# Will this change to a Trainium2 kernel pass its check?

The kernel runs 3 model parts in a row (persimmon, moonl, qwen317) on the 8 cores of one Trainium2 chip. It is written with Tile and Bass and kept as a source tree under src/, which a build step joins into one file. The check builds it, runs it in the instruction-level simulator with the race detector on, and compares the outputs with a reference. The source before the change passes.

## The change

~~~diff
--- a/src/persimmon/opening.py
+++ b/src/persimmon/opening.py
@@ -47,6 +47,8 @@
         self.full[t] = project(self.job, t, self.flipped[t], *self.banks(t), range(4 * i, 4 * i + 4))
     def begin(self, t):
         self.sets[t] = self.rotation.begin(t, self.full[t], *self.banks(t))
+    def measure(self, t):
+        self.rotation.measure(self.sets[t])
     def finish(self, t):
         self.rotation.finish(self.sets[t])
     def flip(self, t, bank):
@@ -58,9 +60,11 @@
         self.begin(0)
         self.all(1)
         self.arrange(1)
+        self.measure(0)
         self.begin(1)
         self.finish(0)
         self.all(2)
+        self.measure(1)
         self.begin(2)
         self.finish(1)
         self.flip(0, 7)
--- a/src/persimmon/program.py
+++ b/src/persimmon/program.py
@@ -26,15 +26,17 @@
                 step()
                 if i == 0:
                     first.flip(t - 2, 7)
+                    first.measure(t - 1)
                 if i == 1:
                     first.finish(t - 1)
             first.begin(t)
         projected(first.full[5])
         step()
         first.flip(4, 7)
+        first.measure(5)
+        step()
         step()
         first.finish(5)
-        step()
         step()
         first.flip(5, 7)
         first.close()
--- a/src/persimmon/rotate.py
+++ b/src/persimmon/rotate.py
@@ -69,16 +69,19 @@
         both = s.turned[:, :, : 2 * TURN]
         s.summed = job.G.tick(pool.tensor_tensor(both, both, s.crossed[:], Op.add))
         return s
+    def measure(self, s):
+        job, dve = self.job, self.job.dve
+        sums, scale = s.sums[:, :8], s.sums[:, 8:]
+        job.touch(s.sums, s.squares)
+        hold(dve, s.squared)
+        s.reduced = job.V.tick(dve.tensor_reduce(sums, s.squares[:], AX.X, Op.add))
+        s.measured = inverse_root(job, scale, sums, 1.0 / HEAD, EPS, s.reduced)
     def finish(self, s):
         job, dve = self.job, self.job.dve
-        sums, scale = s.sums[:, :8], s.sums[:, 8:]
-        job.touch(s.sums, s.qkr, s.squares, s.turned)
-        hold(dve, s.squared)
-        s.reduced = job.V.tick(dve.tensor_reduce(sums, s.squares[:], AX.X, Op.add))
-        ready = inverse_root(job, scale, sums, 1.0 / HEAD, EPS, s.reduced)
-        hold(dve, ready, s.summed, s.flipped)
+        job.touch(s.sums, s.qkr, s.turned)
+        hold(dve, s.measured, s.summed, s.flipped)
         out = s.qkr[:].rearrange("p (h e) -> p h e", h=8)
-        spread = scale.unsqueeze(2).broadcast_to([128, 8, HEAD])
+        spread = s.sums[:, 8:].unsqueeze(2).broadcast_to([128, 8, HEAD])
         s.ready = job.V.tick(dve.tensor_tensor(out, s.turned[:], spread, Op.mult))
     def flip(self, t, s, bank):
         job, m, pe = self.job, self.job.mem, self.job.pe
~~~

## Review

The diff splits a measure step out of finish in rotate.py and calls it earlier in opening.py and program.py. This look asks how rotate.py declares the tiles sums, squares, qkr and turned, and which handles and waits order their use.

~~~text
$ cat -n src/persimmon/rotate.py | sed -n '1,80p'
1	from concourse import mybir
2	from src.common.norms import inverse_root
3	from src.common.order import Ring, hold
4	from src.persimmon.config import EPS, HEAD, SCALE, TILES, TURN
5	Op, Act = mybir.AluOpType, mybir.ActivationFunctionType
6	AX = mybir.AxisListType
7	PARTS = ((slice(0, TURN), slice(TURN, 2 * TURN), -1.0), (slice(TURN, 2 * TURN), slice(0, TURN), 1.0))
8	def spread_rows(job, landed, angles_landed, banks):
9	    m, pe = job.mem, job.pe
10	    job.touch(m.ones, m.small_rows, m.qkv_bias, m.head_gain, *(b.pair for b in banks))
11	    job.ones_ready = job.V.tick(job.dve.memset(m.ones[:], 1.0))
12	    hold(pe, job.ones_ready, landed)
13	    pe.matmul(banks[0].f32, m.ones[:1, :], m.small_rows[:, :512], start=True, stop=True)
14	    full = job.P.tick(pe.matmul(banks[1].f32[:, :384], m.ones[:1, :], m.small_rows[:, 512:], start=True, stop=True))
15	    hold(job.dve, full)
16	    banks[0].free = job.V.tick(job.dve.tensor_copy(m.qkv_bias[:, :512], banks[0].f32))
17	    hold(job.act, full)
18	    job.act.activation(m.qkv_bias[:, 512:], banks[1].f32[:, :256], Act.Copy)
19	    gains = m.head_gain[:].rearrange("p j e -> p (j e)")
20	    banks[1].free = job.A.tick(job.act.activation(gains, banks[1].f32[:, 256:384], Act.Copy))
21	    job.spread_marks = [banks[0].free, banks[1].free]
22	    job.angles_landed = angles_landed
23	def tables(job):
24	    m, pool, G = job.mem, job.pool, job.G
25	    job.touch(m.turn_a, m.turn_b, m.angles, m.head_gain)
26	    hold(pool, *job.spread_marks, job.angles_landed)
27	    cos, sin = m.angles[:, 0], m.angles[:, 1]
28	    for j, scale in ((0, SCALE), (1, 1.0)):
29	        every = lambda cut: m.head_gain[:, j, cut].unsqueeze(1).broadcast_to([128, TILES, cut.stop - cut.start])
30	        rest = slice(2 * TURN, HEAD)
31	        for to, other, sign in PARTS:
32	            pool.tensor_tensor(m.turn_a[:, :, j, to], cos, every(to), Op.mult)
33	            last = G.tick(pool.tensor_tensor(m.turn_b[:, :, j, to], sin, every(other), Op.mult))
34	            hold(pool, last)
35	            last = G.tick(pool.tensor_scalar(m.turn_b[:, :, j, to], m.turn_b[:, :, j, to], sign * scale, None, Op.mult))
36	        last = G.tick(pool.tensor_copy(m.turn_a[:, :, j, rest], every(rest)))
37	        if scale != 1.0:
38	            hold(pool, last)
39	            last = G.tick(pool.tensor_scalar(m.turn_a[:, :, j, :], m.turn_a[:, :, j, :], scale, None, Op.mult))
40	    job.turn_ready = last
41	class Scratch:
42	    def __init__(self, m, i):
43	        self.qk, self.turned, self.squares = (getattr(m, f"{n}{i}") for n in ("qk", "turned", "squares"))
44	        self.crossed, self.qkr, self.sums = (getattr(m, f"{n}{i}") for n in ("crossed", "qkr", "qk_sums"))
45	        self.squared = self.reduced = self.summed = self.flipped = self.ready = None
46	class Rotation:
47	    def __init__(self, job):
48	        self.job, self.sets = job, Ring([Scratch(job.mem, i) for i in range(2)])
49	    def begin(self, t, full, qk_bank, v_bank):
50	        job, m, s = self.job, self.job.mem, self.sets.next()
51	        dve, act, pool = job.dve, job.act, job.pool
52	        job.touch(m.qkv_bias, m.v, m.turn_a, m.turn_b, qk_bank.pair, v_bank.pair)
53	        job.touch(s.qk, s.turned, s.squares, s.crossed)
54	        hold(dve, full, s.squared, s.summed, *job.spread_marks)
55	        flat = s.qk[:].rearrange("p h e -> p (h e)")
56	        qk = qk_bank.free = job.V.tick(dve.tensor_tensor(flat, qk_bank.f32, m.qkv_bias[:, :512], Op.add))
57	        hold(act, qk, s.reduced)
58	        s.squared = job.A.tick(act.activation(s.squares[:], s.qk[:], Act.Square))
59	        v_bank.free = job.V.tick(dve.tensor_tensor(m.v[:, t, :], v_bank.f32[:, :256], m.qkv_bias[:, 512:], Op.add))
60	        job.v_marks[t] = v_bank.free
61	        four = lambda ap: ap.rearrange("p (j h) e -> p j h e", j=2)
62	        spread = lambda ap: ap.unsqueeze(2).broadcast_to([128, 2, 4, ap.shape[-1]])
63	        hold(pool, qk, job.turn_ready, s.ready)
64	        turned = job.G.tick(pool.tensor_tensor(four(s.turned[:]), four(s.qk[:]), spread(m.turn_a[:, t]), Op.mult))
65	        for to, other, _ in PARTS:
66	            crossed = four(s.crossed[:, :, to])
67	            last = job.G.tick(pool.tensor_tensor(crossed, four(s.qk[:, :, other]), spread(m.turn_b[:, t, :, to]), Op.mult))
68	        hold(pool, turned, last)
69	        both = s.turned[:, :, : 2 * TURN]
70	        s.summed = job.G.tick(pool.tensor_tensor(both, both, s.crossed[:], Op.add))
71	        return s
72	    def finish(self, s):
73	        job, dve = self.job, self.job.dve
74	        sums, scale = s.sums[:, :8], s.sums[:, 8:]
75	        job.touch(s.sums, s.qkr, s.squares, s.turned)
76	        hold(dve, s.squared)
77	        s.reduced = job.V.tick(dve.tensor_reduce(sums, s.squares[:], AX.X, Op.add))
78	        ready = inverse_root(job, scale, sums, 1.0 / HEAD, EPS, s.reduced)
79	        hold(dve, ready, s.summed, s.flipped)
80	        out = s.qkr[:].rearrange("p (h e) -> p h e", h=8)
~~~

rotate.py lines 41 to 78 show two Scratch sets in a Ring, with begin waiting on s.squared, s.summed, s.reduced and s.ready of the same set. This look asks what flip waits on after line 80 and what it writes to s.flipped.

~~~text
$ cat -n src/persimmon/rotate.py | sed -n '80,130p'
80	        out = s.qkr[:].rearrange("p (h e) -> p h e", h=8)
81	        spread = scale.unsqueeze(2).broadcast_to([128, 8, HEAD])
82	        s.ready = job.V.tick(dve.tensor_tensor(out, s.turned[:], spread, Op.mult))
83	    def flip(self, t, s, bank):
84	        job, m, pe = self.job, self.job.mem, self.job.pe
85	        job.touch(m.qkT, m.table16, bank.pair, s.qkr)
86	        hold(pe, s.ready, bank.free)
87	        for j in range(4):
88	            last = pe.transpose(bank.b16[:, 128 * j : 128 * j + 128], s.qkr[:, 128 * j : 128 * j + 128], job.ident)
89	        s.flipped = job.P.tick(last)
90	        hold(job.act, s.flipped)
91	        src = bank.b16[:, :512].rearrange("p (j i) -> p j i", j=4)
92	        bank.free = job.A.tick(job.act.activation(m.qkT[:, :, 128 * t : 128 * t + 128], src, Act.Copy))
93	        job.qkT_marks[t] = bank.free
~~~

This look asks in which order opening.py calls begin, finish and flip for the first tiles, and what it puts between them.

~~~text
$ cat -n src/persimmon/opening.py | sed -n '1,80p'
1	from src.common import norms, tables
2	from src.common.stream import Batch
3	from src.persimmon import norm_in, plan
4	from src.persimmon.qkv import project
5	from src.persimmon.rotate import Rotation, spread_rows
6	from src.persimmon.rotate import tables as turn_tables
7	class Opening:
8	    def __init__(self, job):
9	        m = self.mem = job.mem
10	        self.job = job
11	        job.touch(m.rows0, m.rows1)
12	        batches = [Batch(job, engine, f"own_rows{half}") for half, engine in enumerate((job.sp, job.act))]
13	        for j in range(3):
14	            for half, batch in enumerate(batches):
15	                plan.load_own_rows(job, half, j, batch)
16	        self.own = [[b.landed()] for b in batches]
17	        plan.load_inputs(job)
18	        tables.load(job)
19	        self.rows, self.angles = Batch(job, job.act, "rows_landed"), Batch(job, job.act, "angles_landed")
20	        plan.load_rows(job, self.rows, self.angles)
21	        job.act.preload_act_table_set("natural_log_exp_and_others")
22	        norms.constants(job)
23	        job.v_marks, job.qkT_marks = [None] * 6, [None] * 6
24	        self.rotation, self.sets, self.full, self.flipped = Rotation(job), {}, {}, {}
25	    def norm(self, half):
26	        job, m = self.job, self.mem
27	        normed = norm_in.norm_half(job, half, self.own[half])
28	        if not half:
29	            tables.cast(job)
30	            norm_in.columns(job)
31	        job.pe_ready = job.tables_ready
32	        norm_in.flip_half(job, half, normed, m.banks[4:6] if half else m.banks[6:8])
33	    def spread(self, vectors):
34	        tables.vectors(self.job, vectors)
35	        spread_rows(self.job, self.rows.landed(), self.angles.landed(), self.mem.banks[6:8])
36	        turn_tables(self.job)
37	    def arrange(self, half):
38	        marks = norm_in.arrange(self.job, half)
39	        if half:
40	            plan.load_weights(self.job, marks[-2:])
41	        self.flipped.update(dict.fromkeys(range(3 * half, 3 * half + 3), marks))
42	    def banks(self, t):
43	        return (self.mem.banks[t], self.mem.banks[3 + t]) if t < 3 else (self.mem.banks[1], self.mem.banks[3])
44	    def all(self, t):
45	        self.full[t] = project(self.job, t, self.flipped[t], *self.banks(t))
46	    def quarter(self, t, i):
47	        self.full[t] = project(self.job, t, self.flipped[t], *self.banks(t), range(4 * i, 4 * i + 4))
48	    def begin(self, t):
49	        self.sets[t] = self.rotation.begin(t, self.full[t], *self.banks(t))
50	    def finish(self, t):
51	        self.rotation.finish(self.sets[t])
52	    def flip(self, t, bank):
53	        self.rotation.flip(t, self.sets[t], self.mem.banks[bank])
54	    def projections(self, vectors):
55	        self.arrange(0)
56	        self.all(0)
57	        self.spread(vectors)
58	        self.begin(0)
59	        self.all(1)
60	        self.arrange(1)
61	        self.begin(1)
62	        self.finish(0)
63	        self.all(2)
64	        self.begin(2)
65	        self.finish(1)
66	        self.flip(0, 7)
67	        tables.columns(self.job, self.mem.banks[6])
68	    def close(self):
69	        plan.load_bias_rows(self.job, [self.sets[5].summed, self.sets[5].ready])
70	        self.job.result([self.mem.hT], [self.full[5]])
~~~

This look asks how program.py orders its step calls against begin, finish and flip, and where the loop over t and i starts and ends.

~~~text
$ cat -n src/persimmon/program.py | sed -n '1,70p'
1	from src.common.attend import advance, finish
2	from src.persimmon import attention, middle, mlp
3	from src.persimmon.opening import Opening
4	def opening(job, vectors, projected):
5	    m, x, waiting = job.mem, job.exchange, []
6	    def step():
7	        done = next(steps)
8	        if done:
9	            job.result([done[1]], done[2])
10	            waiting.append(done[:2])
11	    with x.block([m.first0[:], m.first1[:]], sends=2):
12	        with job.section():
13	            first = Opening(job)
14	            first.norm(0)
15	        x.gather(m.first0[:], m.firstT0[:])
16	        with job.section():
17	            first.norm(1)
18	        x.gather(m.first1[:], m.firstT1[:])
19	    with job.section():
20	        first.projections(vectors)
21	        steps = attention.begin(job).tiles(range(6), job.send_rows)
22	        advance(steps, 2)
23	        for t in (3, 4, 5):
24	            for i in range(4):
25	                first.quarter(t, i)
26	                step()
27	                if i == 0:
28	                    first.flip(t - 2, 7)
29	                if i == 1:
30	                    first.finish(t - 1)
31	            first.begin(t)
32	        projected(first.full[5])
33	        step()
34	        first.flip(4, 7)
35	        step()
36	        first.finish(5)
37	        step()
38	        step()
39	        first.flip(5, 7)
40	        first.close()
41	    return first.own, steps, waiting
42	def attention_and_up(job, own, steps, waiting, raised):
43	    m, x = job.mem, job.exchange
44	    received = m.numbered("recv", range(6))
45	    for t, rows in waiting:
46	        x.scatter(received[t][:], rows[:])
47	    for t in range(len(waiting), 6):
48	        if t == 4:
49	            with job.section():
50	                advance(steps, 1)
51	                normed = middle.norm_rows(job, 0, own[0], m.ring(0, 1, 7))
52	                middle.flip_half(job, 0, normed, m.banks[0:2])
53	            x.gather(m.gathered0[:], m.flipped0[:])
54	        with job.section():
55	            _, rows, copies = finish(steps)
56	            job.result([rows], copies)
57	        x.scatter(received[t][:], rows[:])
58	    assert next(steps, None) is None
59	    up = mlp.Up(job)
60	    with job.section():
61	        up.blocks(0, range(0, 1))
62	        normed = middle.norm_rows(job, 1, own[1], m.ring(6, 7))
63	        up.blocks(0, range(1, 4))
64	        middle.flip_half(job, 1, normed, m.banks[4:6])
65	    x.gather(m.gathered1[:], m.flipped1[:])
66	    with job.section():
67	        up.blocks(0, range(4, 8))
68	    with job.section():
69	        raised(up.blocks(1, range(8)))
70	    job.up_ready = up.ready
~~~

Those lines showed that program.py line 28 flips tile t-2 in quarter 0, line 30 finishes t-1 in quarter 1, and lines 33 to 39 interleave step with the last tiles. rotate.py line 2 imports inverse_root from src/common/norms.py. This look asks which engines inverse_root uses and what it waits for, and whether it writes scratch of its own.

~~~text
$ cat -n src/common/norms.py | sed -n '1,60p'
1	from concourse import mybir
2	from src.common.order import hold
3	Act = mybir.ActivationFunctionType
4	EPS = {1e-5: 0, 1e-6: 1}
5	def constants(job):
6	    job.touch(job.mem.eps)
7	    for eps, at in EPS.items():
8	        job.eps_ready = job.V.tick(job.dve.memset(job.mem.eps[:, at : at + 1], eps))
9	def inverse_root(job, out, src, scale, eps, ready):
10	    act, A = job.act, job.A
11	    job.touch(job.mem.eps)
12	    hold(act, ready, job.eps_ready)
13	    last = A.tick(act.activation(out, src, Act.Ln, bias=job.mem.eps[: out.shape[0], EPS[eps] : EPS[eps] + 1], scale=scale))
14	    hold(act, last)
15	    return A.tick(act.activation(out, out, Act.Exp, scale=-0.5))
16	def layer_stats(job, parts, eps, room):
17	    dve, V = job.dve, job.V
18	    for i, part in enumerate(parts):
19	        last = V.tick(dve.bn_stats(room[:, 6 * i : 6 * i + 6], part))
20	    hold(dve, last)
21	    last = V.tick(dve.bn_aggr(room[:, 24:26], room[:, : 6 * len(parts)]))
22	    return room[:, 24:25], room[:, 26:27], inverse_root(job, room[:, 26:27], room[:, 25:26], 1.0, eps, last)
~~~

program.py and opening.py gave the issue order; the placement of the Scratch tiles is not yet seen. opening.py line 3 imports plan from src/persimmon. This look asks which tiles lie on or next to the bytes of qk_sums, qkr, squares and turned.

~~~text
$ cat -n src/persimmon/plan.py | sed -n '1,80p'
1	import concourse.bass as bass
2	from src.common import attend
3	from src.common.arena import BF16, F32
4	EIGHT = ("core_a", "core_b", "hbm")
5	SHARDS = {
6	    **{f"persimmon_w_{n}": (None, EIGHT) for n in ("q", "k", "v", "up")},
7	    **{f"persimmon_b_{n}": (EIGHT,) for n in ("q", "k", "v", "up")},
8	    **{f"persimmon_w_{n}": (EIGHT, None) for n in ("o", "down")},
9	}
10	VECTORS = [f"persimmon_{n}" for n in ("g_m", "b_m", "b_up")]
11	def place(mem):
12	    put = mem.place
13	    put("first0", (128, 8, 16, 48), BF16, 0, (0, 0))
14	    put("first1", (128, 8, 16, 48), BF16, 12288, (0, 0))
15	    put("gathered0", (128, 8, 16, 48), BF16, 24576, (1, 4))
16	    put("gathered1", (128, 8, 16, 48), BF16, 36864, (1, 4))
17	    put("hT", (128, 16, 768), BF16, 24576, (0, 0))
18	    for i in range(6):
19	        put(f"recv{i}", (128, 2048), BF16, 4096 * i, (1, 11))
20	    put("wqkv", (128, 3, 16, 256), BF16, 49152, (0, 0))
21	    put("wup", (128, 16, 1024), BF16, 73728, (0, 4))
22	    put("wdn", (128, 8, 2048), BF16, 106496, (0, 6))
23	    put("wo", (128, 2, 2048), BF16, 139264, (0, 2))
24	    put("qkT", (128, 4, 768), BF16, 147456, (1, 2))
25	    put("v", (128, 6, 256), BF16, 153600, (0, 2))
26	    put("hidT", (128, 8, 6, 128), BF16, 139264, (3, 6))
27	    for i in range(2):
28	        put(f"qk{i}", (128, 8, 64), F32, 156672 + 2048 * i, (0, 0))
29	        put(f"turned{i}", (128, 8, 64), F32, 160768 + 2048 * i, (0, 0))
30	        put(f"squares{i}", (128, 8, 64), F32, 164864 + 2048 * i, (0, 0))
31	        put(f"crossed{i}", (128, 8, 32), F32, 168960 + 1024 * i, (0, 0))
32	        put(f"qkr{i}", (128, 512), BF16, 171008 + 1024 * i, (0, 0))
33	        put(f"qk_sums{i}", (128, 16), F32, 180288 + 64 * i, (0, 1))
34	    put("turn_a", (128, 6, 2, 64), F32, 206432, (0.5, 0.5))
35	    put("turn_b", (128, 6, 2, 32), F32, 193536, (0.5, 0.5))
36	    put("angles", (128, 2, 6, 16), BF16, 177792, (0, 0))
37	    put("head_gain", (128, 2, 64), F32, 183744, (0, 0))
38	    put("small_rows", (1, 896), BF16, 184256, (0, 0))
39	    put("norm_cols16", (128, 2, 16), BF16, 179968, (0, 0))
40	    put("norm_cols", (128, 2, 16), F32, 180032, (0, 0))
41	    put("qkv_bias", (128, 768), BF16, 195072, (0.5, 0.5))
42	    put("normed0", (48, 2048), BF16, 147456, (0, 0))
43	    put("normed1", (48, 2048), BF16, 173056, (0, 0))
44	    put("table32", (128, 560), F32, 181248, (0, 0))
45	    put("vec_rows", (128, 128), BF16, 183488, (0, 0))
46	    put("res0", (48, 2048), F32, 156672, (1, 5))
47	    put("res1", (48, 2048), F32, 164864, (1, 7))
48	    for i in range(2):
49	        put(f"relu{i}", (128, 384), F32, 151552 + 1536 * i, (3, 4))
50	    attend.place(mem, "p_", 173056, (1, 2))
51	    for i in range(3):
52	        put(f"send{i}", (128, 2048), BF16, 181248 + 4096 * i, (1, 10))
53	    put("firstT0", (128, 16, 48), BF16, 193536, (0, 0))
54	    put("firstT1", (128, 16, 48), BF16, 195072, (0, 0))
55	    put("flipped0", (128, 16, 48), BF16, 193536, (1, 4))
56	    put("flipped1", (128, 16, 48), BF16, 195072, (1, 4))
57	    put("rows0", (48, 2048), BF16, 196608, (0, 11))
58	    put("rows1", (48, 2048), BF16, 200704, (0, 11))
59	    for t, at in enumerate((39936, 45056, 124160, 173056, 98304, 102400)):
60	        put(f"page{t}", (128, 2048), BF16, at, (9, 9))
61	    put("table16", (128, 560), BF16, 204800, (0, 11))
62	    put("vec_cols", (128, 128), F32, 205920, (0, 11))
63	    put("bias_rows", (33, 2048), BF16, 206432, (1, 7))
64	    put("ones", (33, 128), BF16, 211776, (0, 7))
65	    put("room", (128, 32), F32, 210528, (0, 11))
66	    put("room2", (128, 32), F32, 210656, (0, 11))
67	    put("eps", (128, 2), F32, 210784, (0, 11))
68	def load_inputs(job):
69	    m, ins, load = job.mem, job.ins, job.stream.load
70	    job.touch(m.wqkv, m.norm_cols16)
71	    cols = ((j, ins[f"persimmon_{n}"].rearrange("(p k) -> p k", k=16)) for j, n in enumerate(("g_a", "b_a")))
72	    job.norm_cols_marks = [load(m.norm_cols16[:, j, :], src) for j, src in cols]
73	    job.wqkv_marks = [[], []]
74	    for part in range(2):
75	        for j, n in enumerate("qkv"):
76	            w = ins[f"persimmon_w_{n}"].rearrange("(p k) c -> p k c", k=16)
77	            ks = slice(8 * part, 8 * part + 8)
78	            job.wqkv_marks[part].append(load(m.wqkv[:, j, ks, :], w[:, ks, :]))
79	def load_rows(job, batch, angles):
80	    m, ins, at = job.mem, job.ins, 0
~~~

rotate.py calls tick and hold without defining them; its line 3 imports Ring and hold from src/common/order.py. This look asks how tick increments a semaphore and how hold turns a mark into a wait.

~~~text
$ cat -n src/common/order.py | sed -n '1,45p'
1	from typing import NamedTuple
2	class Mark(NamedTuple):
3	    sem: object
4	    n: int
5	class Clock:
6	    def __init__(self, tc, name):
7	        self.sem, self.n = tc.alloc_semaphore(name), 0
8	    def tick(self, inst):
9	        inst.then_inc(self.sem, 1)
10	        self.n += 1
11	        return Mark(self.sem, self.n)
12	def hold(engine, *marks):
13	    for m in marks:
14	        if m is not None:
15	            engine.wait_ge(m.sem, m.n)
16	class Ring:
17	    def __init__(self, items):
18	        self.items, self.k = list(items), 0
19	    def next(self):
20	        self.k += 1
21	        return self.items[(self.k - 1) % len(self.items)]
22	class Slot:
23	    def __init__(self, t):
24	        self.t, self.free = t, None
~~~

program.py line 1 imports advance and finish from src/common/attend.py, and plan.py line 50 calls attend.place at 173056. This look asks which tiles place puts below qk_sums.

~~~text
$ cat -n src/common/attend.py | sed -n '1,80p'
1	from concourse import mybir
2	from src.common.arena import BF16, F32
3	from src.common.order import Ring, Slot, hold
4	from src.common.warm import keep
5	Op, Act = mybir.AluOpType, mybir.ActivationFunctionType
6	AX = mybir.AxisListType
7	def place(mem, prefix, at, phases):
8	    for i in range(2):
9	        mem.place(f"{prefix}probs{i}", (128, 768), BF16, at + 1536 * i, phases)
10	        mem.place(f"{prefix}probsT{i}", (128, 768), BF16, at + 3072 + 1536 * i, phases)
11	        mem.place(f"{prefix}mixT{i}", (128, 256), BF16, at + 6144 + 512 * i, phases)
12	    mem.place(f"{prefix}soft_room", (128, 8), F32, at + 7168, phases)
13	def advance(steps, n):
14	    for _ in range(n):
15	        assert next(steps) is None
16	def finish(steps):
17	    while (done := next(steps)) is None:
18	        pass
19	    return done
20	class Unit:
21	    def __init__(self, tile, head):
22	        self.tile, self.head, self.keys = tile, head, 128 * (tile + 1)
23	class Attention:
24	    def __init__(self, job, view):
25	        m = job.mem
26	        self.job, self.view = job, view
27	        self.score_banks = Ring([m.banks[0:2], m.banks[2:4]])
28	        self.flip_banks, self.mix_bank = m.ring(4, 5), m.banks[6]
29	        self.out_banks, self.late_banks = m.ring(7), m.ring(7, 0, 1, 2, 3)
30	        pair = lambda name: Ring([Slot(getattr(m, f"{view.prefix}{name}{i}")) for i in range(2)])
31	        self.probs, self.flips, self.mixes = pair("probs"), pair("probsT"), pair("mixT")
32	        self.room = getattr(m, f"{view.prefix}soft_room")
33	        self.rooms = Ring([self.room[:, 2 * i : 2 * i + 2] for i in range(4)])
34	        self.chunks, self.copies = [], []
35	    def tiles(self, tiles, send):
36	        units = [Unit(t, h) for t in tiles for h in range(self.view.heads)]
37	        n = len(units)
38	        for i in range(-2, n + 1):
39	            keep(self.job, self.out_banks.items[0], self.view.fillers.get(i, 0))
40	            if i + 2 < n:
41	                self.scores(units[i + 2])
42	            if 0 <= i + 1 < n:
43	                self.soften(units[i + 1])
44	            if 0 <= i < n:
45	                self.flip(units[i])
46	            if i >= 1:
47	                self.mix(units[i - 1])
48	            done = [self.output(self.out_banks) for _ in range(min(self.view.chunks_a_step, len(self.chunks)))]
49	            if i >= 1 and units[i - 1].head == self.view.heads - 1:
50	                self.collect(units[i - 1], send(units[i - 1].tile))
51	            yield done[-1] if done else None
52	        while self.chunks:
53	            yield self.output(self.late_banks)
54	    def scores(self, u):
55	        job, pe = self.job, self.job.pe
56	        banks = self.score_banks.next()
57	        u.pair, u.banks = banks[0].pair, banks if u.keys > 512 else banks[:1]
58	        job.touch(u.pair, job.mem.table16, *self.view.operands[0])
59	        hold(pe, *(b.free for b in u.banks), *self.view.score_marks(u.tile))
60	        for start in range(0, u.keys, 512):
61	            stop = min(start + 512, u.keys)
62	            terms = self.view.score_terms(u.head, u.tile, slice(start, stop))
63	            for j, (q, k) in enumerate(terms):
64	                ends = stop < u.keys and j == len(terms) - 1
65	                pe.matmul(u.pair[:, start:stop], q, k, start=j == 0, stop=ends)
66	        u.scored = job.P.tick(pe.matmul(u.pair[:, u.keys - 128 : u.keys], job.ident, job.causal, start=False, stop=True))
67	    def soften(self, u):
68	        job = self.job
69	        u.probs, room = self.probs.next(), self.rooms.next()
70	        top, u.total = room[:, 0:1], room[:, 1:2]
71	        job.touch(u.pair, self.room, u.probs.t)
72	        u.p, s = u.probs.t[:, : u.keys], u.pair[:, : u.keys]
73	        hold(job.dve, u.scored)
74	        maxed = job.V.tick(job.dve.tensor_reduce(top, s, AX.X, Op.max, negate=True))
75	        hold(job.act, maxed, u.probs.free)
76	        u.exped = job.A.tick(job.act.activation(u.p, s, Act.Exp, bias=top, accum_out=u.total))
77	        for bank in u.banks:
78	            bank.free = u.exped
79	    def flip(self, u):
80	        job, dve, pe = self.job, self.job.dve, self.job.pe
~~~

opening.py line 69 passes summed and ready of set 5 to plan.load_bias_rows. This look asks what plan.py after line 79 makes of those marks and which DMA loads write over the opening's tiles.

~~~text
$ cat -n src/persimmon/plan.py | sed -n '79,140p'
79	def load_rows(job, batch, angles):
80	    m, ins, at = job.mem, job.ins, 0
81	    job.touch(m.small_rows, m.angles)
82	    for n in ("b_q", "b_k", "b_v", "g_qn", "g_kn"):
83	        src = ins[f"persimmon_{n}"].rearrange("(o c) -> o c", o=1)
84	        batch.load(m.small_rows[:, at : at + src.shape[1]], src)
85	        at += src.shape[1]
86	    for j, n in enumerate(("cos", "sin")):
87	        angles.load(m.angles[:, j], ins[f"persimmon_{n}"].rearrange("(t p) c -> p t c", p=128))
88	def load_weights(job, after):
89	    m, ins, load = job.mem, job.ins, job.stream.load
90	    job.touch(m.wo, m.wup, m.wdn)
91	    wo = ins["persimmon_w_o"].rearrange("(k p) c -> p k c", p=128)
92	    job.wo_marks = [load(m.wo[:, k, :], wo[:, k, :], after) for k in range(2)]
93	    wup = ins["persimmon_w_up"].rearrange("(k p) c -> p k c", p=128)
94	    job.wup_marks = [load(m.wup[:, 4 * k : 4 * k + 4, :], wup[:, 4 * k : 4 * k + 4, :]) for k in range(4)]
95	    wdn = ins["persimmon_w_down"].rearrange("(k p) c -> p k c", p=128)
96	    job.wdn_marks = [load(m.wdn[:, 2 * k : 2 * k + 2, :], wdn[:, 2 * k : 2 * k + 2, :]) for k in range(4)]
97	def load_own_rows(job, half, j, batch):
98	    rows, first = getattr(job.mem, f"rows{half}"), job.rank if batch.engine is job.sp else job.rank_on_act
99	    row = first * 16 + 128 * (3 * half + j)
100	    batch.load(rows[16 * j : 16 * j + 16, :], job.ins["persimmon_x"][bass.ds(row, 16), :])
101	def load_bias_rows(job, after):
102	    job.touch(job.mem.bias_rows)
103	    job.bias_row_marks = []
104	    for row, n in ((0, "b_o"), (32, "b_down")):
105	        b = job.ins[f"persimmon_{n}"].rearrange("(o c) -> o c", o=1)
106	        job.bias_row_marks.append(job.stream.load(job.mem.bias_rows[row : row + 1, :], b, after))
~~~

plan.py lines 46 and 47 place res0 and res1, of 48 rows, over qk, turned, squares, crossed and qkr in a later phase; who writes those two is not yet seen. program.py line 2 imports middle from src/persimmon. This look asks where middle.py names res and what it waits for.

~~~text
$ grep -rnE . src/persimmon/middle.py
1:from concourse import mybir
2:from src.common.flip import flip_rows
3:from src.common.fold import fold
4:from src.common.norms import layer_stats
5:from src.common.order import hold
6:from src.common.tables import column
7:from src.persimmon.config import BLOCKS, EPS, WIDTH
8:Op = mybir.AluOpType
9:ROWS = 48
10:def norm_rows(job, half, own, banks):
11:    m, dve = job.mem, job.dve
12:    rows, res = getattr(m, f"rows{half}"), getattr(m, f"res{half}")
13:    received = [getattr(m, f"recv{3 * half + j}") for j in range(3)]
14:    job.touch(res, rows, m.room2, m.ones, m.bias_rows)
15:    hold(job.pe, job.bias_row_marks[0], job.ones_ready)
16:    hold(dve, *own)
17:    bias = m.ones[0:1, :], m.bias_rows[0:1, :]
18:    marks, read = fold(job, list(enumerate(received)), ROWS, WIDTH, banks, rows, res, bias)
19:    hold(dve, *marks)
20:    parts = [res[:, 512 * i : 512 * i + 512] for i in range(4)]
21:    mean, scale, ready = layer_stats(job, parts, EPS, m.room2[:ROWS, :])
22:    hold(dve, ready)
23:    job.result(received, [read])
24:    return job.V.tick(dve.tensor_scalar(rows[:], res[:], mean, scale, Op.subtract, Op.mult))
25:def flip_half(job, half, normed, banks):
26:    m = job.mem
27:    rows, out = getattr(m, f"rows{half}"), getattr(m, f"flipped{half}")
28:    job.touch(rows, m.vec_cols)
29:    block = lambda k: rows[:, 128 * k : 128 * k + 128]
30:    gain, bias = (lambda k: column(job, "persimmon_g_m", k)), (lambda k: column(job, "persimmon_b_m", k))
31:    marks, _ = flip_rows(job, block, ROWS, BLOCKS, banks, out, gain, bias, (normed,))
32:    job.result([out], marks)
~~~

middle.py line 15 holds PE on bias_row_marks[0], which plan.py line 106 takes from job.stream.load; opening.py line 2 names src/common/stream.py. This look asks how the stream orders its loads and whether a load waits on marks that stand behind the moved finish.

~~~text
$ cat -n src/common/stream.py | sed -n '1,30p'
1	from src.common.order import Mark, hold
2	class Stream:
3	    def __init__(self, job, depth):
4	        self.job, self.depth, self.count = job, depth, 0
5	        self.sems = [job.tc.alloc_semaphore(f"load{i}") for i in range(depth)]
6	    def load(self, dst, src, after=()):
7	        sp, lap, sem = self.job.sp, self.count // self.depth, self.sems[self.count % self.depth]
8	        if lap:
9	            sp.wait_ge(sem, 16 * lap)
10	        hold(sp, *after)
11	        sp.dma_start(dst, src).then_inc(sem, 16)
12	        self.count += 1
13	        return Mark(sem, 16 * lap + 16)
14	class Batch:
15	    def __init__(self, job, engine, name):
16	        self.engine, self.sem, self.count = engine, job.tc.alloc_semaphore(name), 0
17	    def load(self, dst, src):
18	        self.engine.dma_start(dst, src).then_inc(self.sem, 16)
19	        self.count += 1
20	    def landed(self):
21	        return Mark(self.sem, 16 * self.count)
~~~

stream.py line 10 places the bias row load after summed and ready of set 5. middle.py line 18 passes res to fold from src/common/fold.py, whose lines are unseen. This look asks which engine writes res there and whether it waits on PE work that stands behind bias_row_marks[0] of middle.py line 15.

~~~text
$ cat -n src/common/fold.py | sed -n '1,50p'
1	from concourse import mybir
2	from src.common.order import hold
3	from src.common.tables import adder
4	Op = mybir.AluOpType
5	def fold(job, received, rows, width, banks, base, out, bias=None, first_row=0):
6	    pe, dve, marks, part = job.pe, job.dve, [], slice(first_row, rows)
7	    job.touch(job.mem.table16)
8	    for n in range(width // 512):
9	        bank, cut = banks.next(), slice(512 * n, 512 * n + 512)
10	        job.touch(bank.pair)
11	        hold(pe, bank.free)
12	        if bias:
13	            pe.matmul(bank.f32[:rows, :], bias[0][:, :rows], bias[1][:, cut], start=True, stop=False)
14	        for at, (j, tile) in enumerate(received):
15	            first, ends = not bias and at == 0, at == len(received) - 1
16	            last = pe.matmul(bank.f32[:rows, :], adder(job, j, rows), tile[:, cut], start=first, stop=ends)
17	        full = job.P.tick(last)
18	        hold(dve, full)
19	        bank.free = job.V.tick(dve.tensor_tensor(out[part, cut], bank.f32[part, :], base[part, cut], Op.add))
20	        marks.append(bank.free)
21	    return marks, full
~~~

fold.py lines 17 to 19 show DVE writing res only after PE's full, and PE stands behind bias_row_marks[0]. The touched set is unchanged. The question left for the run is whether the moved finish and the earlier reduction keep each access ordered.

## Verdict

1. The change moves the reduction, Ln and Exp of finish into measure, called earlier; finish(5) moves one step later. Flips, begins, projections and the number of steps stay.
2. squares: measure(t) holds s.squared. measure(t) is issued before begin(t+2), whose ACT hold on s.reduced (rotate.py 57) still guards the overwrite.
3. qk_sums, the risk that weighs most: measure(t+2) rewrites the scale that finish(t) reads. finish(t) is issued before begin(t+2), hence before measure(t+2). DVE's count then covers s.ready when ACT waits on s.reduced (norms.py 12). finish(t) held s.measured, so Ln had read the sums before the next reduction.
4. turned and qkr: finish still holds s.summed and s.flipped; flip(t-2) precedes finish(t); begin(t+2) holds s.ready on Pool.
5. Placement: plan.py 33 gives qk_sums 180288 to 180416; p_soft_room ends at 180256 (173056+7168+32), send0 starts at 181248. res0 and res1 lie over the rotation scratch; fold.py 18 and 19 write them after PE, held on bias_row_marks[0] (middle.py 15), whose load waits for summed and ready of set 5 (opening.py 69).
6. Counts and queues: each hold names an already issued increment, clocks only rise, so no cycle appears.
7. measure and finish together touch the same tiles.
8. Result: likely passes.

Forecast: passes.

## The check

~~~text
tile_stack_persimmon_moonl_qwen317.py: 43 modules, 1902 lines
Relative error of output 0 in the simulator: 3.856e-03
Relative error of output 1 in the simulator: 5.331e-03
Relative error of output 2 in the simulator: 5.075e-03
1 passed
~~~

## What the pass rests on

The check passed with relative errors of 3.856e-03, 5.331e-03 and 5.075e-03, so the moved finish kept its order in that run. This patch asks whether the wait of finish on s.measured is what orders DVE's read of the scale after ACT's Exp, now that measure stands apart from finish.

In finish, DVE holds on s.measured, the mark of ACT's Exp that writes the scale half of qk_sums. The other two marks, s.summed from Pool and s.flipped from PE, do not follow that Exp: Pool waits in begin on qk, turn_ready and s.ready. Without s.measured, DVE's multiply in finish(0) reads the scale of qk_sums0 with nothing ordering it after ACT's Ln and Exp. The race detector should likely report a RaceCondition between DVE and ACT on qk_sums0.

~~~diff
--- a/src/persimmon/rotate.py
+++ b/src/persimmon/rotate.py
@@ -79,7 +79,7 @@
     def finish(self, s):
         job, dve = self.job, self.job.dve
         job.touch(s.sums, s.qkr, s.turned)
-        hold(dve, s.measured, s.summed, s.flipped)
+        hold(dve, s.summed, s.flipped)
         out = s.qkr[:].rearrange("p (h e) -> p h e", h=8)
         spread = s.sums[:, 8:].unsqueeze(2).broadcast_to([128, 8, HEAD])
         s.ready = job.V.tick(dve.tensor_tensor(out, s.turned[:], spread, Op.mult))
~~~

The build should go through and the simulator should stop with a RaceCondition on qk_sums0 between ACT's write of the scale and DVE's multiply in finish; an uninitialized read there is the less likely outcome.

~~~text
tile_stack_persimmon_moonl_qwen317.py: 43 modules, 1902 lines
E   concourse.bass_interp.WorkerRaceCondition: Worker process crashed during simulation: 2 (exit code 1), 3 (exit code 1), 4 (exit code 1)
E   Worker 2 raised bass_rust.RaceCondition: Single-core race (core 1)
E   READ(timed_kernel/qk_sums0_121) without proper synchronization with prior op WRITE(timed_kernel/qk_sums0_121) which is Activation instruction #53, but this READ is only synchronized with Activation instructions through #46.
E   Prior Instruction I-638 : ACT Activation wait:S[act_count]>=19 out=[dt.float32@timed_kernel/qk_sums0_121_set+8:[[16, 128], [1, 8]]] in=[dt.float32@timed_kernel/qk_sums0_121_set+8:[[16, 128], [1, 8]], 0, -0.5, 0] func=ActivationFunctionType.Exp  update:S[act_count]++1 layer=timed_kernel
E   Current Instruction I-655 : DVE TensorTensor wait:S[pool_count]>=15 out=[dt.bfloat16@timed_kernel/qkr0_120_set:[[512, 128], [1, 512]]] in=[dt.float32@timed_kernel/turned0_117_set:[[512, 128], [1, 512]], dt.float32@timed_kernel/qk_sums0_121_set+8:[[16, 128], [1, 8], [0, 64]]] op=AluOpType.mult  update:S[dve_count]++1 layer=timed_kernel
E   Prior WRITE AP: PhysicalAccessPattern(ap=[[16, 128], [1, 8]], offset=8, dtype=dt.float32, dynamic_ap_info=None, memref='timed_kernel/qk_sums0_121', memsetref='timed_kernel/qk_sums0_121_set', shape_register=None, bass_ap=None)
E   Current READ AP: PhysicalAccessPattern(ap=[[16, 128], [1, 8], [0, 64]], offset=8, dtype=dt.float32, dynamic_ap_info=None, memref='timed_kernel/qk_sums0_121', memsetref='timed_kernel/qk_sums0_121_set', shape_register=None, bass_ap=None)
E   Shadow view of prior WRITE:382
E   Shadow view of current READ:405
E   Prior Instruction Traceback:
E     File "test_sim_stack_persimmon_moonl_qwen317.py", line 1161, in test_tile_stack_persimmon_moonl_qwen317
E       _rtest()
E     File "test_sim_stack_persimmon_moonl_qwen317.py", line 867, in test_tile_stack_persimmon_moonl_qwen317
E       _ret = tile_stack_persimmon_moonl_qwen317_kernel(tc, ins, outs)
E     File "src/main.py:9, in tile_stack_persimmon_moonl_qwen317_kernel
E       schedule__run(common_job__Job(tc, ins, outs))
E     File "src/schedule.py:20, in schedule__run
E       opened = persimmon_program__opening(job, schedule__VECTORS, lambda mark: moonl_plan__load_projections(job, [mark]))
E     File "src/persimmon/program.py:20, in persimmon_program__opening
E       first.projections(vectors)
E     File "src/persimmon/opening.py:63, in projections
E       self.measure(0)
E     File "src/persimmon/opening.py:51, in measure
E       self.rotation.measure(self.sets[t])
E     File "src/persimmon/rotate.py:78, in measure
E       s.measured = common_norms__inverse_root(job, scale, sums, 1.0 / persimmon_config__HEAD, persimmon_config__EPS, s.reduced)
E     File "src/common/norms.py:15, in common_norms__inverse_root
E       return A.tick(act.activation(out, out, common_norms__Act.Exp, scale=-0.5))
E   Current Instruction Traceback:
E     File "test_sim_stack_persimmon_moonl_qwen317.py", line 1161, in test_tile_stack_persimmon_moonl_qwen317
E       _rtest()
E     File "test_sim_stack_persimmon_moonl_qwen317.py", line 867, in test_tile_stack_persimmon_moonl_qwen317
E       _ret = tile_stack_persimmon_moonl_qwen317_kernel(tc, ins, outs)
E     File "src/main.py:9, in tile_stack_persimmon_moonl_qwen317_kernel
E       schedule__run(common_job__Job(tc, ins, outs))
E     File "src/schedule.py:20, in schedule__run
E       opened = persimmon_program__opening(job, schedule__VECTORS, lambda mark: moonl_plan__load_projections(job, [mark]))
E     File "src/persimmon/program.py:20, in persimmon_program__opening
E       first.projections(vectors)
E     File "src/persimmon/opening.py:65, in projections
...
E     File "src/persimmon/rotate.py:85, in finish
E       s.ready = job.V.tick(dve.tensor_tensor(out, s.turned[:], spread, persimmon_rotate__Op.mult))
E   caused by RuntimeError: in instruction I-655: OpDebugInfo(OpDebugInfoData { op_name: None, tensorizer_id: None, filename: Some("tile_stack_persimmon_moonl_qwen317.py"), lineno: Some(1601), bass_funcname: Some("persimmon_rotate__Rotation.finish"), kernel_name: Some("test_tile_stack_persimmon_moonl_qwen317:timed_kernel"), 
E   (The other workers' errors are in this exception's `raised`, and on stderr.)
1 failed
~~~

## Why

The changed kernel passed. In src/persimmon/rotate.py, measure keeps the mark of ACT's Exp (src/common/norms.py line 15) as s.measured, and finish holds DVE on that mark before its multiply reads the scale half of qk_sums. The mark is a count of act_count, so it still serves when begin(1) stands between measure(0) and finish(0). With s.measured alone taken out of that hold, worker 2 raised a RaceCondition on core 1: DVE's read of qk_sums0 in finish was synchronized with ACT only through instruction #46, while the Exp was #53. The runs do not isolate the guards on squares, turned and qkr, or the reuse of qk_sums two tiles later. In these runs, DVE's multiply held with a wait on the Exp's mark before it, and raced when that wait was removed.

Read before the verdict: src/persimmon/rotate.py:1-80, src/persimmon/rotate.py:80-130, src/persimmon/opening.py:1-80, src/persimmon/program.py:1-70, src/common/norms.py:1-60, src/persimmon/plan.py:1-80, src/common/order.py:1-45, src/common/attend.py:1-80, src/persimmon/plan.py:79-140, src/common/stream.py:1-30, src/common/fold.py:1-50.
